# Will this change to a Trainium2 kernel pass its check?

The kernel runs 3 model parts in a row (pythia1b, helium, granmoe) on the 8 cores of one Trainium2 chip. It is written with Tile and Bass and kept as a source tree under src/, which a build step joins into one file. The check builds it, runs it in the instruction-level simulator with the race detector on, and compares the outputs with a reference. The source before the change passes.

## The change

~~~diff
--- a/src/granmoe/plan.py
+++ b/src/granmoe/plan.py
@@ -12,7 +12,7 @@
         self.angle_row = a("tail", 4992, "g_angle_row", [1, 64], BF, (0, 6))
         self.w_o = a("mlp", 36864, "g_w_o", [P, 1024], BF, (8, 10))
         self.keys = [a("hm", 3072 * j, f"g_keys{j}", [P, 24, 64], BF, (8, 9)) for j in range(3)]
-        self.v = [a("early", 32768 + 3072 * j, f"g_v{j}", [P, 24, 64], BF, (9, 10)) for j in range(3)]
+        self.v = [a("early", 20608 + 3072 * j, f"g_v{j}", [P, 24, 64], BF, (9, 10)) for j in range(3)]
         self.kt = a("early", 0, "g_kt", [P, PAIRS, KEYS], BF, (9, 10))
         self.y1 = a("small", 0, "g_y1", [P, K, ROWS], BF, (0, 11))
         self.sq = a("early", 14720, "g_sq", [P, K, ROWS], BF, (10, 10))
--- a/src/pythia1b/plan.py
+++ b/src/pythia1b/plan.py
@@ -48,7 +48,7 @@
         self.y = [a("late", 6144 + 3072 * j, f"y{j}", [P, 8, HALF], BF, (0, 10)) for j in range(2)]
         self.own = [[a("small", 6144 + 768 * (1 - h) + 384 * j, f"own{h}{j}", [P, HALF], BF, (5, 11)) for j in range(2)] for h in range(2)]
         self.seen = a("const", 1824, "seen", [1, 16], BF, (0, 1))
-        self.acc = [a("early", 24576, "acc0", [P, 4, HALF], F32, (10, 10)), a("early", 56320, "acc1", [P, 4, HALF], F32, (6, 6))]
+        self.acc = [a("early", 29824, "acc0", [P, 4, HALF], F32, (10, 10)), a("early", 56320, "acc1", [P, 4, HALF], F32, (6, 6))]
         self.rows = [[a("mlp", 16384 + 4096 * j, f"rows0{j}", [Q, 2, 8, P], BF, (10, 11)) for j in range(2)], a("small", 8448, "rows1", [Q, 2, 1, 256], BF, (6, 11))]
         self.late_rows = k.nc.dram_tensor("late_rows", [Q, 2, 8, 256], BF)
 
--- a/src/schedule.py
+++ b/src/schedule.py
@@ -51,7 +51,7 @@
 def attention_and_late_rows(k):
     p = k.py
     with Section(k) as s:
-        k.stream.run(s, helium_load.gate_up(k, 0))
+        k.stream.run(s, helium_load.gate_up(k, 0) + granmoe_load.projections(k) + helium_load.gate_up(k, 1))
         rest = scores.emit(k, s)
         up.tiles(k, s, LATE, (0,))
         project.turn_values(k, s)
@@ -84,7 +84,6 @@
         up.tiles(k, s, EARLY, (1, 2))
         fold.tile_on_dve(k, s, LATE, 1)
         up.tiles(k, s, EARLY, (3, 4))
-        k.stream.run(s, granmoe_load.projections(k))
     for j in range(2):
         k.x.gather_tiles(p.y[j][:], p.own[LATE][j][:])
 def helium(k):
@@ -92,8 +91,6 @@
     with Section(k) as s:
         last = [(f, *up.product(k, s, EARLY, f)) for f in (5, 6, 7)]
         up.finish(k, s, EARLY, *last[0])
-        wait(k.nc.sync, k.mark["hid", EARLY, 5])
-        k.stream.run(s, helium_load.gate_up(k, 1))
         gains = helium_norm.gains(k, s, 0)
         for one in last[1:]:
             up.finish(k, s, EARLY, *one)
@@ -106,15 +103,14 @@
         for f, made in enumerate(first):
             gate.finish(k, s, f, *made, root)
         gate.tiles(k, s, (3,), root)
+        wait(k.nc.sync, last[-1][-1])
+        k.stream.run(s, helium_load.down(k) + granmoe_load.output(k) + granmoe_load.cache(k, "k"))
     rows.send(k, p.late_rows, p.rows[LATE])
     with Section(k) as s:
         gate.tiles(k, s, (4, 5, 6), root)
         keys.pad(k, s)
-        k.stream.run(s, helium_load.down(k))
-        k.stream.run(s, granmoe_load.output(k))
-        k.stream.run(s, granmoe_load.cache(k, "k"))
+        k.stream.run(s, granmoe_load.cache(k, "v"))
     with Section(k) as s:
-        k.stream.run(s, granmoe_load.cache(k, "v"))
         helium_down.tiles(k, s, range(8))
     k.x.scatter_parts(k.he.recv[0][:], k.he.part[0][:])
     with Section(k) as s:
~~~

## Review

The diff moves regions in the memory plans and pulls weight loads to earlier sections. What does src/schedule.py order before and after the first of the moved loads?

~~~text
$ cat -n src/schedule.py | sed -n '1,80p'
1	from src.common import rows, setup, warm
2	from src.common.exchange import Exchange
3	from src.common.kernel import Kernel
4	from src.common.names import ACT, ENG
5	from src.common.order import Section, wait
6	from src.granmoe import keys, load as granmoe_load, mix as granmoe_mix, norm as granmoe_norm, output, project as granmoe_project
7	from src.granmoe import rotation, scores as granmoe_scores
8	from src.granmoe.plan import Plan as GranmoePlan
9	from src.helium import down as helium_down, fold as helium_fold, gate, load as helium_load, norm as helium_norm
10	from src.helium.config import LAST
11	from src.helium.plan import Plan as HeliumPlan
12	from src.pythia1b import down, fold, load, mix, norm, project, scores, tables, up
13	from src.pythia1b.config import EARLY, LATE
14	from src.pythia1b.plan import Plan as PythiaPlan
15	EVEN, ODD = range(0, 16, 2), range(1, 16, 2)
16	def run(tc, ins, outs):
17	    k = Kernel(tc, ins, outs)
18	    setup.place(k)
19	    k.py, k.he, k.gr = PythiaPlan(k), HeliumPlan(k), GranmoePlan(k)
20	    targets = [*k.py.recv[LATE], *k.py.recv[EARLY], *k.py.y, k.gr.y1, *k.he.recv, k.gr.recv, k.he.rows, *k.py.rows[EARLY]]
21	    with tc.manual_schedule():
22	        setup.early(k)
23	        first_loads(k)
24	        k.x = Exchange(k, [t[:] for t in targets] + [k.py.late_rows[:, :, :, :]], 17)
25	        first_rows(k)
26	        attention_and_late_rows(k)
27	        late_exchange(k)
28	        helium(k)
29	        granmoe(k)
30	        ends(k)
31	        k.x.close()
32	    k.arena.close()
33	def first_loads(k):
34	    with Section(k) as s:
35	        load.rows(k, s)
36	        k.nc.scalar.preload_act_table(ACT.Sqrt)
37	        k.stream.batch(s, k.small[5], load.angles(k) + granmoe_load.angles(k), k.nc.scalar)
38	        k.stream.batch(s, k.small[0], k.vectors[0].loads(), k.nc.sync)
39	        k.stream.batch(s, k.small[1], k.vectors[1].loads(), k.nc.sync)
40	        wait(k.nc.gpsimd, k.mark["x", 2])
41	        s.frees(k.pool.up(k.nc.gpsimd.memset(k.py.seen[:], 0.0)), k.py.seen)
42	def first_rows(k):
43	    load.own_columns(k)
44	    with Section(k) as s:
45	        for name, marks in zip(("w_k", "w_q", "w_v"), (k.stream.run(s, w) for w in load.projections(k))):
46	            for i, mark in enumerate(marks):
47	                k.mark[name, i] = mark
48	        k.stream.run(s, load.weights(k))
49	        vectors, more = norm.emit(k, s)
50	        project.emit(k, s, vectors, more)
51	def attention_and_late_rows(k):
52	    p = k.py
53	    with Section(k) as s:
54	        k.stream.run(s, helium_load.gate_up(k, 0))
55	        rest = scores.emit(k, s)
56	        up.tiles(k, s, LATE, (0,))
57	        project.turn_values(k, s)
58	        for one in rest:
59	            scores.divide(k, s, *one)
60	        up.tiles(k, s, LATE, (1, 2))
61	        mix.turn(k, s, LATE)
62	        up.tiles(k, s, LATE, (3,))
63	        mix.values(k, s, LATE)
64	        up.tiles(k, s, LATE, (4,))
65	        mix.turn(k, s, EARLY)
66	        up.tiles(k, s, LATE, (5,))
67	        mix.values(k, s, EARLY)
68	        up.tiles(k, s, LATE, (6, 7))
69	        s.frees(k.mark["scores"], p.q, p.k)
70	    with Section(k) as s:
71	        tables.residual(k, s)
72	        rotation.spread(k, s)
73	    rotation.emit(k)
74	    for j, which in enumerate((EVEN, ODD)):
75	        with Section(k) as s:
76	            down.tiles(k, s, LATE, which)
77	        k.x.scatter_parts(p.recv[LATE][j][:], p.part[LATE][j][:])
78	def late_exchange(k):
79	    p = k.py
80	    with Section(k) as s:
~~~

Lines 53 to 69 of src/schedule.py are the section that now takes three loads, with scores, up of the late rows and mix of both halves; down of the late rows comes in later sections, lines 74 to 77. What follows in the later sections?

~~~text
$ cat -n src/schedule.py | sed -n '78,157p'
78	def late_exchange(k):
79	    p = k.py
80	    with Section(k) as s:
81	        up.tiles(k, s, EARLY, (0,))
82	        wait(k.nc.vector, k.mark["hid", EARLY, 0])
83	        fold.tile_on_dve(k, s, LATE, 0)
84	        up.tiles(k, s, EARLY, (1, 2))
85	        fold.tile_on_dve(k, s, LATE, 1)
86	        up.tiles(k, s, EARLY, (3, 4))
87	        k.stream.run(s, granmoe_load.projections(k))
88	    for j in range(2):
89	        k.x.gather_tiles(p.y[j][:], p.own[LATE][j][:])
90	def helium(k):
91	    p = k.py
92	    with Section(k) as s:
93	        last = [(f, *up.product(k, s, EARLY, f)) for f in (5, 6, 7)]
94	        up.finish(k, s, EARLY, *last[0])
95	        wait(k.nc.sync, k.mark["hid", EARLY, 5])
96	        k.stream.run(s, helium_load.gate_up(k, 1))
97	        gains = helium_norm.gains(k, s, 0)
98	        for one in last[1:]:
99	            up.finish(k, s, EARLY, *one)
100	        k.nc.scalar.preload_act_table(ACT.Sqrt)
101	        gains += helium_norm.gains(k, s, 1)
102	        total = helium_norm.squares(k, s)
103	        first = [gate.first_products(k, s, gains), *(gate.products(k, s, f) for f in (1, 2))]
104	        rows.turn(k, s, p.own[LATE], (0, 1), p.rows[LATE], p.rows[LATE][:, :, 0])
105	        root = helium_norm.root(k, s, total)
106	        for f, made in enumerate(first):
107	            gate.finish(k, s, f, *made, root)
108	        gate.tiles(k, s, (3,), root)
109	    rows.send(k, p.late_rows, p.rows[LATE])
110	    with Section(k) as s:
111	        gate.tiles(k, s, (4, 5, 6), root)
112	        keys.pad(k, s)
113	        k.stream.run(s, helium_load.down(k))
114	        k.stream.run(s, granmoe_load.output(k))
115	        k.stream.run(s, granmoe_load.cache(k, "k"))
116	    with Section(k) as s:
117	        k.stream.run(s, granmoe_load.cache(k, "v"))
118	        helium_down.tiles(k, s, range(8))
119	    k.x.scatter_parts(k.he.recv[0][:], k.he.part[0][:])
120	    with Section(k) as s:
121	        helium_down.tiles(k, s, range(8, 16))
122	        output.zeros(k, s)
123	def granmoe(k):
124	    p, he = k.py, k.he
125	    with Section(k) as s:
126	        down.tiles(k, s, EARLY, EVEN[:2])
127	        helium_fold.tile(k, s, 0)
128	    k.x.send(k.gr.y1[:], he.own[0][:, LAST], repeat="R p t -> S p R t")
129	    k.x.scatter_parts(he.recv[1][:], he.part[1][:])
130	    with Section(k) as s:
131	        k.nc.scalar.preload_act_table(ACT.Sqrt)
132	        down.tiles(k, s, EARLY, EVEN[2:6])
133	        h, squared = granmoe_norm.rows(k, s)
134	        root = granmoe_norm.root(k, s, squared)
135	        there = granmoe_project.emit(k, s, h, root)
136	        down.tiles(k, s, EARLY, EVEN[6:])
137	    k.x.scatter_parts(p.recv[EARLY][0][:], p.part[EARLY][0][:])
138	    with Section(k) as s:
139	        new, _ = granmoe_project.turn(k, s, there)
140	        down.tiles(k, s, EARLY, ODD[:2])
141	        folded = helium_fold.tile_on_dve(k, s, 1)
142	        down.tiles(k, s, EARLY, ODD[2:4])
143	        rows.turn(k, s, he.own, (0, 1), he.rows, he.rows[:, :, :, 0], folded)
144	        helium_fold.arrived(k, s)
145	    rows.send_tiles(k, he.rows)
146	    with Section(k) as s:
147	        down.tiles(k, s, EARLY, ODD[4:])
148	        folded = fold.tile_on_dve(k, s, EARLY, 0)
149	    k.x.scatter_parts(p.recv[EARLY][1][:], p.part[EARLY][1][:])
150	    with Section(k) as s:
151	        turned = keys.pairs(k, s, range(12))
152	        wait(k.nc.sync, turned[5])
153	        rows.turn(k, s, p.own[EARLY], (0,), p.rows[EARLY][0], p.rows[EARLY][0][:, :, 0], folded)
154	        there = granmoe_scores.emit(k, s, turned)
155	        there = granmoe_mix.turn(k, s, there)
156	    rows.send(k, p.rows[EARLY][0], p.rows[EARLY][0])
157	    out = k.outs[0]
~~~

The schedule lines give order but not placement. How does src/common/order.py wait and free, and what does a Section do at its ends?

~~~text
$ cat -n src/common/order.py | sed -n '1,57p'
1	class Count:
2	    def __init__(self, tc, name):
3	        self.name, self.sem = name, tc.alloc_semaphore(name)
4	        self.n = 0
5	        self.entry = 0
6	        self.seen = {}
7	    def up(self, inst, after=None, by=1):
8	        if after is not None and after[1] > after[0].entry:
9	            inst.wait_op(after[0].sem, after[1] - after[0].entry, "sem-ge")
10	        inst.then_inc(self.sem, by)
11	        self.n += by
12	        return self, self.n
13	def flat(marks):
14	    for mark in marks:
15	        if isinstance(mark, list):
16	            yield from flat(mark)
17	        elif mark is not None:
18	            yield mark
19	def wait(engine, *marks):
20	    for mark in flat(marks):
21	        count, value = mark
22	        if value > count.entry and value > count.seen.get(engine, 0):
23	            engine.wait_ge(count.sem, value - count.entry)
24	            count.seen[engine] = value
25	class Section:
26	    def __init__(self, k):
27	        self.k, self.done, self.last, self.constants = k, {}, {}, {}
28	    def __enter__(self):
29	        for count in self.k.counts:
30	            count.entry = count.n
31	            count.seen = {}
32	        self.guard = self.k.tc.tile_critical(done=self.done)
33	        self.guard.__enter__()
34	        self.banks = {}
35	        self.k.section = self
36	        return self
37	    def frees(self, mark, *tensors):
38	        count, value = mark
39	        assert value > count.entry, "a mark from before this section"
40	        for t in tensors:
41	            before = self.last.get((t.name, count.name))
42	            self.last[t.name, count.name] = (count, max(value, before[1] if before else 0), t)
43	    def __exit__(self, *exc):
44	        if exc[0] is None:
45	            for bank in self.banks.values():
46	                for mark in flat([bank.free]):
47	                    if mark[1] > mark[0].entry:
48	                        self.frees(mark, bank.tensor)
49	            for count, value, t in self.last.values():
50	                self.done.setdefault((count.sem, value - count.entry), []).append(t[:])
51	            for count in self.k.counts:
52	                if count.n > count.entry:
53	                    self.done.setdefault((count.sem, count.n - count.entry), [])
54	            if self.done:
55	                self.done[next(iter(self.done))].extend(t[:] for t in self.constants.values())
56	            self.k.section = None
57	        return self.guard.__exit__(*exc)
~~~

Which offsets, sizes and lifetimes does src/pythia1b/plan.py give to its tiles, acc0 among them?

~~~text
$ cat -n src/pythia1b/plan.py | sed -n '1,53p'
1	from src.common.names import BF, F32, P
2	from src.pythia1b.config import FF_TILES, HALF, K, Q, ROWS
3	class Plan:
4	    def __init__(self, k):
5	        a = k.arena.place
6	        self.w_k = a("early", 0, "w_k", [P, K, 256], BF, (0, 2))
7	        self.w_q = a("early", 8192, "w_q", [P, K, 256], BF, (0, 2))
8	        self.w_v = a("early", 16384, "w_v", [P, K, 256], BF, (0, 2))
9	        self.x = [a("early", 24576 + 4096 * i, f"x{i}", [P, 2048], BF, (0, 1)) for i in range(3)]
10	        self.xt = a("early", 36864, "xt", [P, K, ROWS], BF, (1, 2))
11	        self.ha = a("early", 49152, "ha", [P, K, ROWS + 2], BF, (1, 2))
12	        self.hm = a("hm", 0, "hm", [P, K, ROWS + 2], BF, (1, 6))
13	        self.w_o = a("mlp", 0, "w_o", [P, 2, 2048], BF, (0, 10))
14	        self.w_up = [a("mlp", 8192 * (1 + i), f"w_up{i}", [P, 4, 1024], BF, (0, 6)) for i in range(4)]
15	        self.w_down = [a("mlp", 8192 * (5 + i), f"w_down{i}", [P, 2, 2048], BF, (0, 10)) for i in range(4)]
16	        self.stats = a("att", 14208, "stats", [P, 2, 4, 6], F32, (1, 2))
17	        self.sums = a("att", 14400, "sums", [P, 2], F32, (1, 2))
18	        self.junk = a("att", 5376, "junk", [P, 2048], BF, (1, 1))
19	        self.mv = a("att", 14496, "mv", [P, 2, 3], F32, (1, 2))
20	        self.var = a("att", 14528, "var", [P, 2, 2], F32, (1, 2))
21	        self.split = a("att", 14560, "split", [P, 2, 2, 3], BF, (1, 2))
22	        self.mean = a("part", 6144, "mean_bc", [P, ROWS], F32, (2, 8))
23	        self.root = a("part", 7680, "root_bc", [P, ROWS], F32, (2, 8))
24	        self.tmp = [a("part", 9216 + 1536 * i, f"tmp{i}", [P, ROWS], F32, (2, 2)) for i in range(2)]
25	        self.pre = [a("part", 9216 + 768 * i, f"pre{i}", [P, HALF], F32, (3, 8)) for i in range(4)]
26	        self.folded = a("const", 1632, "folded", [P, 14, 2], F32, (2, 6))
27	        self.up_bias = a("const", 1760, "up_bias", [P, FF_TILES, 2], F32, (2, 6))
28	        self.soft = a("const", 1536, "soft", [Q, 4, 4], F32, (3, 4))
29	        self.bias = a("const", 1600, "bias_od", [P, 2], F32, (0, 11))
30	        self.xc = a("att", 2304, "xc", [P, 3, 256], BF, (1, 6))
31	        self.angle_rows = a("att", 1536, "angle_rows", [Q, 2, P], BF, (0, 1))
32	        self.angles = a("part", 2048, "angles", [Q, 4, 4, 32], BF, (0, 2))
33	        self.xct = a("att", 0, "xct", [P, 2, ROWS], BF, (0, 11))
34	        self.cos = a("att", 3840, "cos", [64, ROWS], BF, (0, 2))
35	        self.sin = a("att", 4608, "sin", [64, ROWS], BF, (0, 2))
36	        self.k = a("att", 5376, "k", [P, 2, ROWS], BF, (2, 4))
37	        self.q = a("att", 6912, "q", [P, 2, ROWS], BF, (2, 4))
38	        self.v = a("att", 8448, "v", [P, 3, 256], BF, (2, 4))
39	        self.vt = a("part", 0, "vt", [P, 2, ROWS], BF, (2, 4))
40	        self.turn = a("att", 9984, "turn", [64, 2, ROWS], F32, (2, 2))
41	        self.p = [a("att", 9984 + 768 * i, f"p{i}", [Q, ROWS], BF, (3, 4)) for i in range(4)]
42	        self.pt = [a("att", 3840, "pt_early", [P, 2, HALF], BF, (4, 4)), a("att", 13056, "pt_late", [P, 3, HALF], BF, (4, 4))]
43	        self.mix = [a("att", 1536, "mix_early", [P, 2, HALF], BF, (4, 10)), a("att", 4608, "mix_late", [P, 2, HALF], BF, (4, 5))]
44	        self.hid = [[a("hid", 3072 * (1 - h) + 384 * f, f"hid{h}{f}", [P, HALF], BF, (4, 5) if h else (6, 10)) for f in range(FF_TILES)] for h in range(2)]
45	        self.part = [[a("part", 3072 * j, f"part{h}{j}", [P, 8, HALF], BF, (5, 6) if h else (10, 11)) for j in range(2)] for h in range(2)]
46	        self.recv = [None, [a("late", 3072 * j, f"recv1{j}", [P, 8, HALF], BF, (0, 6)) for j in range(2)]]
47	        self.recv[0] = [a(*at, f"recv0{j}", [P, 8, HALF], BF, life) for j, (at, life) in enumerate(((("att", 2304), (7, 11)), (("mlp", 24576), (10, 11))))]
48	        self.y = [a("late", 6144 + 3072 * j, f"y{j}", [P, 8, HALF], BF, (0, 10)) for j in range(2)]
49	        self.own = [[a("small", 6144 + 768 * (1 - h) + 384 * j, f"own{h}{j}", [P, HALF], BF, (5, 11)) for j in range(2)] for h in range(2)]
50	        self.seen = a("const", 1824, "seen", [1, 16], BF, (0, 1))
51	        self.acc = [a("early", 24576, "acc0", [P, 4, HALF], F32, (10, 10)), a("early", 56320, "acc1", [P, 4, HALF], F32, (6, 6))]
52	        self.rows = [[a("mlp", 16384 + 4096 * j, f"rows0{j}", [Q, 2, 8, P], BF, (10, 11)) for j in range(2)], a("small", 8448, "rows1", [Q, 2, 1, 256], BF, (6, 11))]
53	        self.late_rows = k.nc.dram_tensor("late_rows", [Q, 2, 8, 256], BF)
~~~

Which offsets, sizes and lifetimes does src/granmoe/plan.py give, g_v among them?

~~~text
$ cat -n src/granmoe/plan.py | sed -n '1,30p'
1	from src.common.names import BF, F32, P
2	from src.granmoe.config import K, KEYS, PAIRS, ROWS
3	class Plan:
4	    def __init__(self, k):
5	        a = k.arena.place
6	        self.w_q = a("tail", 0, "g_w_q", [P, K, P], BF, (0, 10))
7	        self.w_kv = a("tail", 2048, "g_w_kv", [P, K, P], BF, (0, 10))
8	        self.rot = a("tail", 4096, "g_rot", [P, 3, P], BF, (0, 10))
9	        self.sel = a("small", 384, "g_sel", [P, 2, P], BF, (0, 6))
10	        self.swp = a("small", 896, "g_swp", [P, 2, P], BF, (0, 6))
11	        self.angles = a("tail", 4864, "g_angles", [P, 64], BF, (5, 6))
12	        self.angle_row = a("tail", 4992, "g_angle_row", [1, 64], BF, (0, 6))
13	        self.w_o = a("mlp", 36864, "g_w_o", [P, 1024], BF, (8, 10))
14	        self.keys = [a("hm", 3072 * j, f"g_keys{j}", [P, 24, 64], BF, (8, 9)) for j in range(3)]
15	        self.v = [a("early", 32768 + 3072 * j, f"g_v{j}", [P, 24, 64], BF, (9, 10)) for j in range(3)]
16	        self.kt = a("early", 0, "g_kt", [P, PAIRS, KEYS], BF, (9, 10))
17	        self.y1 = a("small", 0, "g_y1", [P, K, ROWS], BF, (0, 11))
18	        self.sq = a("early", 14720, "g_sq", [P, K, ROWS], BF, (10, 10))
19	        self.h = a("early", 15104, "g_h", [P, K, ROWS], BF, (10, 10))
20	        self.root = a("early", 15488, "g_root", [P, ROWS], F32, (10, 10))
21	        self.qkv = a("early", 15584, "g_qkv", [P, 2, ROWS], BF, (10, 10))
22	        self.qb = a("early", 15680, "g_qb", [P, PAIRS * 52], BF, (10, 10))
23	        self.vn = a("early", 16928, "g_vn", [ROWS, 64], BF, (10, 10))
24	        self.p = a("early", 17056, "g_p", [48, KEYS], BF, (10, 10))
25	        self.pt = a("early", 17728, "g_pt", [P, 3, 48], BF, (10, 10))
26	        self.mix = a("early", 18016, "g_mix", [P, ROWS], BF, (10, 10))
27	        self.y2 = a("early", 18112, "g_y2", [P, K, ROWS], BF, (11, 11))
28	        self.rows = a("early", 18496, "g_rows", [ROWS, 1024], BF, (11, 11))
29	        self.soft = a("early", 20544, "g_soft", [48, 4], F32, (10, 10))
30	        self.recv = a("small", 3072, "g_recv", [P, 8, 192], BF, (0, 11))
~~~

Where does src/helium/plan.py place the gate, up and down weights that the change loads earlier?

~~~text
$ cat -n src/helium/plan.py | sed -n '1,22p'
1	from src.common.names import BF, F32, P
2	from src.helium.config import FF, K, PARTS, ROWS
3	class Plan:
4	    def __init__(self, k):
5	        a = k.arena.place
6	        self.w_gate = [a("early", at, f"w_gate{i}", [P, K, PARTS[i][1]], BF, (3, 8)) for i, at in enumerate((0, 32768))]
7	        self.w_up = [a("early", at, f"h_w_up{i}", [P, K, PARTS[i][1]], BF, (3, 8)) for i, at in enumerate((16384, 44544))]
8	        self.w_down = [a("mlp", 8192 * (1 + i), f"h_w_down{i}", [P, 2, 2048], BF, (8, 9)) for i in range(3)]
9	        self.w_down.append(a("mlp", 32768, "h_w_down3", [P, 1, 2048], BF, (8, 9)))
10	        self.g = [a("early", 56320 + 768 * i, f"g{i}", [P, ROWS], F32, (8, 8)) for i in range(2)]
11	        self.u = [a("early", 57856 + 768 * i, f"u{i}", [P, ROWS], F32, (8, 8)) for i in range(2)]
12	        self.root = a("early", 59392, "root", [P, ROWS], F32, (8, 8))
13	        self.sq = [a("att", 11520 + 1536 * i, f"sq{i}", [P, 4, ROWS], BF, (8, 8)) for i in range(2)]
14	        self.acc = [a("part", 0 + 1536 * i, f"h_acc{i}", [P, 2, ROWS], F32, (8, 8)) for i in range(2)]
15	        self.sums = a("small", 11008, "h_sums", [P, ROWS], BF, (8, 8))
16	        self.seen = a("small", 9472, "h_seen", [1, 16], BF, (10, 10))
17	        self.h = [a("att", 5376 + 3072 * j, f"h{j}", [P, 8, ROWS], BF, (8, 8)) for j in range(2)]
18	        self.hid = [a("hid", 384 * f, f"h_hid{f}", [P, ROWS], BF, (8, 9)) for f in range(len(FF))]
19	        self.part = [a("part", 6144 + 3072 * j, f"h_part{j}", [P, 8, ROWS], BF, (9, 10)) for j in range(2)]
20	        self.recv = [a("late", 3072 * j, f"h_recv{j}", [P, 8, ROWS], BF, (9, 11)) for j in range(2)]
21	        self.own = [a("small", 7680 + 384 * j, f"h_own{j}", [P, ROWS], BF, (10, 11)) for j in range(2)]
22	        self.rows = a("mlp", 8192, "h_rows", [96, 2, 2, 8, P], BF, (10, 11))
~~~

The change puts g_v at bytes 20608 to 29824 of early (20608 plus 3 times 3072), inside h_w_up0, and h_w_down0 starts at mlp 8192, where w_up0 of src/pythia1b/plan.py starts. Hazards so far are g_v over h_w_up0, and h_w_down and g_keys over w_up and hm. What does gate.py read and free?

~~~text
$ cat -n src/helium/gate.py | sed -n '1,45p'
1	from src.common.names import ACT, ALU, P
2	from src.common.order import wait
3	from src.helium.config import FF, K, ROWS
4	ORDER = [2 * r + j for j in range(2) for r in range(8)]
5	def step(k, w, f, out, i):
6	    nc, p, n, c = k.nc, k.he, FF[f], ORDER[i]
7	    weights = w[f // 4][:, c, f % 4 * P:f % 4 * P + n]
8	    return nc.tensor.matmul(out, lhsT=weights, rhs=p.h[c % 2][:, c // 2, :], start=i == 0, stop=i == K - 1)
9	def products(k, s, f):
10	    nc, p, n = k.nc, k.he, FF[f]
11	    bank = k.banks.next(s)
12	    wait(nc.tensor, bank.free)
13	    outs = [bank.f[0:n, 0:ROWS], bank.f[0:n, ROWS:2 * ROWS]]
14	    for w, out in zip((p.w_gate, p.w_up), outs):
15	        for i in range(K):
16	            inst = step(k, w, f, out, i)
17	    done = k.pe.up(inst)
18	    s.frees(done, p.w_gate[f // 4], p.w_up[f // 4], *p.h)
19	    return (bank, bank), outs, done
20	def first_products(k, s, gains):
21	    nc, p = k.nc, k.he
22	    banks = [k.banks.next(s) for _ in range(2)]
23	    wait(nc.tensor, *(bank.free for bank in banks))
24	    outs = [bank.f[:, 0:ROWS] for bank in banks]
25	    for i in range(K):
26	        wait(nc.tensor, gains[i])
27	        for w, out in zip((p.w_gate, p.w_up), outs):
28	            inst = step(k, w, 0, out, i)
29	    return banks, outs, k.pe.up(inst)
30	def finish(k, s, f, banks, outs, done, root):
31	    nc, p, n = k.nc, k.he, FF[f]
32	    g, u = p.g[f % 2], p.u[f % 2]
33	    wait(nc.vector, done, root, k.mark.get(("g", f % 2)))
34	    banks[0].free = k.dve.up(nc.vector.tensor_tensor(out=g[0:n], in0=outs[0], in1=p.root[0:n], op=ALU.mult))
35	    wait(nc.scalar, banks[0].free)
36	    b = k.act.up(nc.scalar.activation(out=g[0:n], in_=g[0:n], func=ACT.Silu))
37	    banks[1].free = k.dve.up(nc.vector.tensor_tensor(out=u[0:n], in0=outs[1], in1=p.root[0:n], op=ALU.mult))
38	    wait(nc.vector, b, banks[1].free)
39	    there = k.dve.up(nc.vector.tensor_tensor(out=p.hid[f][0:n], in0=g[0:n], in1=u[0:n], op=ALU.mult))
40	    k.mark["g", f % 2] = there
41	    s.frees(there, p.hid[f], g, u, p.root)
42	    s.frees(b, g)
43	def tiles(k, s, which, root):
44	    for f in which:
45	        finish(k, s, f, *products(k, s, f), root)
~~~

What is the last element of an up.product result, which the new wait on sync uses?

~~~text
$ cat -n src/pythia1b/up.py | sed -n '1,30p'
1	from src.common import matmul
2	from src.common.names import ACT, ALU, P
3	from src.common.order import wait
4	from src.pythia1b import norm
5	from src.pythia1b.config import HALF, K, LATE, columns
6	def product(k, s, half, f):
7	    p = k.py
8	    bank = k.banks.next(s)
9	    first = columns(half).start
10	    n = HALF + 2 if half == LATE else HALF
11	    pairs = [(p.w_up[c // 4][:, c % 4, f * P:(f + 1) * P], p.hm[:, c, first:first + n]) for c in range(K)]
12	    done = matmul.group(k, bank, bank.f[:, 0:n], pairs)
13	    s.frees(done, p.hm, *p.w_up)
14	    return bank, done
15	def finish(k, s, half, f, bank, done):
16	    nc, p = k.nc, k.py
17	    pre, kept, m = p.pre[f % 4], p.folded[:, 6 + f, :], None
18	    if half == LATE:
19	        wait(nc.vector, done)
20	        m = k.dve.up(nc.vector.tensor_tensor(out=kept, in0=bank.f[:, HALF:HALF + 2], in1=p.up_bias[:, f, :], op=ALU.add))
21	        s.frees(m, p.up_bias)
22	    m = norm.centre(k, bank, done, HALF, columns(half), pre, kept[:, 0:1], m, k.mark.get(("pre", f % 4)))
23	    wait(nc.scalar, m)
24	    there = k.act.up(nc.scalar.activation(out=p.hid[half][f][:], in_=pre[:], func=ACT.Gelu_apprx_tanh, bias=kept[:, 1:2], scale=1.0))
25	    k.mark["hid", half, f] = k.mark["pre", f % 4] = there
26	    s.frees(there, p.hid[half][f], pre, p.folded)
27	    s.frees(m, p.mean, p.root, p.folded)
28	def tiles(k, s, half, which):
29	    for f in which:
30	        finish(k, s, half, f, *product(k, s, half, f))
~~~

up.product returns bank and done, so last[-1][-1] is the TensorE mark of product 7, and gate.products frees w_gate and w_up by f // 4. Which lines in src/ touch xt, ha, x tiles, hm, keys, v, kt or acc, that the moved writes now meet earlier?

~~~text
$ grep -rnE '\.(xt|ha|x|hm|keys|v|kt|acc)\b[^.(]' src
src/schedule.py:24:        k.x = Exchange(k, [t[:] for t in targets] + [k.py.late_rows[:, :, :, :]], 17)
src/pythia1b/mix.py:26:        pairs = [(p.v[0:n, j, m * P:(m + 1) * P], p.pt[half][0:n, j, :]) for j, n in key_tiles(half)]
src/pythia1b/mix.py:31:    s.frees(done, p.v, p.pt[half])
src/pythia1b/norm.py:8:        m = k.dve.up(nc.vector.bn_stats(out=p.stats[:, i, c, :], in_=p.x[i][:, 512 * c:512 * c + 512]))
src/pythia1b/norm.py:13:    m = k.act.up(act.activation(out=p.junk[:], in_=p.x[2][:], func=ACT.Copy, accum_out=p.sums[:, 0:1]))
src/pythia1b/norm.py:15:    m = k.act.up(act.activation(out=p.junk[:], in_=p.x[2][:], func=ACT.Square, bias=p.mv[:, 1, 2:3], scale=1.0, accum_out=p.sums[:, 1:2]), after=m)
src/pythia1b/norm.py:22:    pairs = [(bank.b[:, c * P:(c + 1) * P], p.x[i][:, first(c):first(c) + 509:4]) for c in range(8)]
src/pythia1b/norm.py:24:    k.mark["xt", i, h] = evacuate.copy(k, reader, bank, done, p.xt[:, 8 * h:8 * h + 8, i * P:(i + 1) * P], bank.b.rearrange("p (c t) -> p c t", c=8))
src/pythia1b/norm.py:25:    s.frees(bank.free, p.xt)
src/pythia1b/norm.py:34:        s.frees(turned[1], p.x[i])
src/pythia1b/norm.py:37:            for t, at in ((p.ha, 0), (p.hm, 32)):
src/pythia1b/project.py:13:        return k.act.up(engine.activation(out=out[:, c, ALL], in_=p.xt[:, c, :], func=ACT.Copy, scale=k.col(name, c)))
src/pythia1b/project.py:14:    return k.dve.up(nc.vector.tensor_scalar_mul(out[:, c, ALL], p.xt[:, c, :], k.col(name, c)))
src/pythia1b/project.py:23:            inst = nc.tensor.matmul(bank.f[:, 0:N], lhsT=w[:, c, m * P:(m + 1) * P], rhs=p.ha[:, c, :], start=c == 0, stop=c == K - 1)
src/pythia1b/project.py:44:    there = evacuate.copy(k, nc.vector, bank, done, p.v[:].rearrange("p i e -> p (i e)"), bank.b[:, 0:6 * P])
src/pythia1b/project.py:46:    s.frees(there, p.v)
src/pythia1b/project.py:52:    ready = [gain(k, p.ha, "pythia1b_g_a", c, nc.scalar if c in ON_ACT else nc.vector) for c in range(K)]
src/pythia1b/project.py:57:        hm = gain(k, p.hm, "pythia1b_g_m", c, nc.vector)
src/pythia1b/project.py:77:    s.frees(hm, p.xt, p.hm)
src/pythia1b/project.py:78:    s.frees(ready[15], p.xt)
src/pythia1b/project.py:79:    s.frees(ready[14], p.xt)
src/pythia1b/project.py:80:    s.frees(stats[0], *p.x, p.stats)
src/pythia1b/project.py:81:    s.frees(stats[1], p.x[2])
src/pythia1b/project.py:82:    s.frees(v1[1], p.ha, p.w_v)
src/pythia1b/plan.py:9:        self.x = [a("early", 24576 + 4096 * i, f"x{i}", [P, 2048], BF, (0, 1)) for i in range(3)]
src/pythia1b/plan.py:10:        self.xt = a("early", 36864, "xt", [P, K, ROWS], BF, (1, 2))
src/pythia1b/plan.py:11:        self.ha = a("early", 49152, "ha", [P, K, ROWS + 2], BF, (1, 2))
src/pythia1b/plan.py:12:        self.hm = a("hm", 0, "hm", [P, K, ROWS + 2], BF, (1, 6))
src/pythia1b/plan.py:38:        self.v = a("att", 8448, "v", [P, 3, 256], BF, (2, 4))
src/pythia1b/plan.py:51:        self.acc = [a("early", 24576, "acc0", [P, 4, HALF], F32, (10, 10)), a("early", 56320, "acc1", [P, 4, HALF], F32, (6, 6))]
src/pythia1b/fold.py:7:    recv, out, acc = p.recv[half][j], p.own[half][j], p.acc[half]
src/pythia1b/up.py:11:    pairs = [(p.w_up[c // 4][:, c % 4, f * P:(f + 1) * P], p.hm[:, c, first:first + n]) for c in range(K)]
src/pythia1b/up.py:13:    s.frees(done, p.hm, *p.w_up)
src/pythia1b/load.py:7:        k.mark["x", i] = k.stream.batch(s, k.small[2 + i], [(p.x[i], p.x[i][:], x[i * P:(i + 1) * P, :])], k.nc.scalar)
src/pythia1b/load.py:15:        pool.tensor_copy(out=p.xc[:, i, :], in_=p.x[i][:, bass.ds(first, 256)])
src/granmoe/mix.py:22:            v = p.v[j][0:n, 2 * i:2 * i + 2, :].rearrange("p b e -> p (b e)")
src/granmoe/mix.py:34:    s.frees(done, p.pt, *p.v)
src/granmoe/project.py:29:    new = k.stream.load(s, p.v[2], p.v[2][64:65, :, :], p.vn[:])
src/granmoe/project.py:38:        marks.append(count.up(copy(out=p.kt[r, :, 320], in_=src)))
src/granmoe/project.py:39:        s.frees(marks[-1], p.qb, p.kt)
(57 lines in all)
~~~

What do the pages in docs/ say of critical sections and of their waits at entry?

~~~text
$ grep -rnE 'tile_critical|critical section' docs
(library or docs, not printed)
~~~

docs/trainium-docs/programming-models/02-tile.md treats critical sections from line 118 on, first without done and then with it. Which accesses does an entry wait for?

~~~text
$ cat -n docs/trainium-docs/programming-models/02-tile.md | sed -n '112,178p'
(library or docs, not printed)
~~~

For a section with done, 02-tile.md says that Tile orders an instruction of the body behind what was done before to the tensors it touches, that at a body's edges it also orders tensors which alloc_sbuf_tensor_at put on the same bytes under different names, and that the kernel has to list true values. w_gate1 spans early 32768 to 44544 over x2 and xt. Are the frees of x2, xt and ha in src/pythia1b/norm.py true?

~~~text
$ cat -n src/pythia1b/norm.py | sed -n '1,60p'
1	from src.common import evacuate, matmul, setup, transpose, warm
2	from src.common.names import ACT, ALU, P
3	from src.common.order import wait
4	from src.pythia1b.config import EPS, K, ROWS
5	def statistics(k, i):
6	    nc, p = k.nc, k.py
7	    for c in range(4):
8	        m = k.dve.up(nc.vector.bn_stats(out=p.stats[:, i, c, :], in_=p.x[i][:, 512 * c:512 * c + 512]))
9	    return k.dve.up(nc.vector.bn_aggr(out=p.var[:, i, :], in_=p.stats[:, i]), after=m)
10	def statistics_on_act(k, s):
11	    nc, p = k.nc, k.py
12	    act = nc.scalar
13	    m = k.act.up(act.activation(out=p.junk[:], in_=p.x[2][:], func=ACT.Copy, accum_out=p.sums[:, 0:1]))
14	    m = k.act.up(act.activation(out=p.mv[:, 1, 2:3], in_=p.sums[:, 0:1], func=ACT.Copy, scale=-1.0 / 2048), after=m)
15	    m = k.act.up(act.activation(out=p.junk[:], in_=p.x[2][:], func=ACT.Square, bias=p.mv[:, 1, 2:3], scale=1.0, accum_out=p.sums[:, 1:2]), after=m)
16	    s.frees(m, p.junk, p.sums)
17	    return m
18	def turn(k, s, i, h, reader):
19	    nc, p = k.nc, k.py
20	    bank = k.banks.next(s)
21	    first = lambda c: 512 * (2 * h + c // 4) + c % 4
22	    pairs = [(bank.b[:, c * P:(c + 1) * P], p.x[i][:, first(c):first(c) + 509:4]) for c in range(8)]
23	    done = transpose.into(k, bank, pairs, P)
24	    k.mark["xt", i, h] = evacuate.copy(k, reader, bank, done, p.xt[:, 8 * h:8 * h + 8, i * P:(i + 1) * P], bank.b.rearrange("p (c t) -> p c t", c=8))
25	    s.frees(bank.free, p.xt)
26	    return done
27	def emit(k, s):
28	    nc, p = k.nc, k.py
29	    act, dve = nc.scalar, nc.vector
30	    warm.fill(k, s, 20)
31	    statistics(k, 0)
32	    for i in range(3):
33	        turned = [turn(k, s, i, h, dve if i == 2 and h == 0 else act) for h in range(2)]
34	        s.frees(turned[1], p.x[i])
35	        if i == 1:
36	            vectors = k.vectors[0].turn(s)
37	            for t, at in ((p.ha, 0), (p.hm, 32)):
38	                cols = k.vectors[0].cols[:, at:at + 2 * K].rearrange("p (v c) -> p c v", v=2)
39	                more = k.dve.up(dve.tensor_copy(out=t[:, :, ROWS:], in_=cols), after=vectors)
40	                s.frees(more, t)
41	        if i < 2:
42	            warm.fill(k, s, (6, 16)[i])
43	    return vectors, more
44	def root(k, s, first, last):
45	    nc, p = k.nc, k.py
46	    eps = setup.eps_column(k, EPS)
47	    wait(nc.scalar, first)
48	    k.act.up(nc.scalar.activation(out=p.mv[:, 0, 0:2], in_=p.var[:, :, 1], func=ACT.Sqrt, bias=eps, scale=1.0))
49	    rooted = k.act.up(nc.scalar.activation(out=p.mv[:, 0, 2:3], in_=p.sums[:, 1:2], func=ACT.Sqrt, bias=eps, scale=1.0 / 2048), after=last)
50	    nc.scalar.preload_act_table(ACT.Exp)
51	    k.dve.up(nc.vector.tensor_scalar_mul(p.mv[:, 1, 0:2], p.var[:, :, 0], -1.0), after=first)
52	    m = k.dve.up(nc.vector.reciprocal(out=p.mv[:, 0, :], in_=p.mv[:, 0, :]), after=rooted)
53	    m = k.dve.up(nc.vector.tensor_copy(out=p.split[:, :, 0, :], in_=p.mv[:]), after=m)
54	    m = k.dve.up(nc.vector.tensor_tensor(out=p.split[:, :, 1, :], in0=p.mv[:], in1=p.split[:, :, 0, :], op=ALU.subtract), after=m)
55	    s.frees(m, p.var, p.mv, p.split)
56	    return m
57	def spread(k, s, m):
58	    nc, p = k.nc, k.py
59	    marks = []
60	    for v, out, engine in ((1, p.mean, nc.scalar), (0, p.root, nc.scalar)):
~~~

norm.py lines 13 to 17 and 34, with project.py lines 77 to 82, list the ends of x, xt and ha, so those frees answer yes; own_columns reads x[2] on gpsimd outside a section, where Tile orders it. Does the changed kernel pass the check?

## Verdict

1. The change loads gate_up 1 and the granmoe projections in the attention section, w_down, g_w_o and g_keys in the first helium section, g_v in the second; g_v and acc0 move.
2. w_gate1 and h_w_up1 cover early 32768 to 56320, over x2, xt and ha. project.py 77 to 82, with the mark that norm.py 17 returns, and norm.py 34 list the last readers; 02-tile.md says that with done and true listed values Tile orders, at a section's edges, tensors that alloc_sbuf_tensor_at put on the same bytes under different names. Closed.
3. h_w_down, g_w_o and g_keys overwrite w_up and hm in the body that reads them, and Tile adds no wait between instructions of one body. The section edge ordered them before; now wait(sync, last[-1][-1]) does. up.py 12 to 14 make that the TensorE mark of product 7, issued after 5 and 6. This risk weighs most, and it is closed.
4. g_v takes 20608 to 29824 inside h_w_up0 while gate tiles 4 to 6 run. gate.py 7 gives w[f // 4], so they read part 1; products 1 to 3 free part 0 one section earlier. Closed.
5. acc0 takes 29824 to 32896 (4 times 192 times 4 is 3072), from the end of g_v; g_soft ends at 20560. Closed.
6. Sync waits on products that need none of the loads behind it. No cycle was seen. exchange.py was unread, so queue use there stays open but likely harmless.

Forecast: passes.

## The check

~~~text
tile_stack_pythia1b_helium_granmoe.py: 49 modules, 1497 lines
Relative error of output 0 in the simulator: 3.685e-03
Relative error of output 1 in the simulator: 4.546e-03
Relative error of output 2 in the simulator: 4.608e-03
1 passed
~~~

## What the pass rests on

The check passed on the changed kernel, with relative errors of at most 4.608e-03. The weightiest guard was the wait of sync on the TensorE mark of product 7. Does the check fail once that line alone is gone, and with which message?

The line wait(k.nc.sync, last[-1][-1]) holds the loads of h_w_down, g_w_o and g_keys until the up products 5, 6 and 7 of the same body have read w_up and hm. These share bytes: h_w_down0 starts at mlp 8192 like w_up0, and g_keys0 at hm 0 like hm. Tile adds no wait between the instructions of one body, so without the line sync likely starts those loads while TensorE still reads the old tiles. The race detector should then report a write by DMA against a matmul read of w_up or hm.

~~~diff
--- a/src/schedule.py
+++ b/src/schedule.py
@@ -103,7 +103,6 @@
         for f, made in enumerate(first):
             gate.finish(k, s, f, *made, root)
         gate.tiles(k, s, (3,), root)
-        wait(k.nc.sync, last[-1][-1])
         k.stream.run(s, helium_load.down(k) + granmoe_load.output(k) + granmoe_load.cache(k, "k"))
     rows.send(k, p.late_rows, p.rows[LATE])
     with Section(k) as s:
~~~

Data race: the race detector likely names the DMA write of h_w_down0 against TensorE reads of w_up0 in products 5 to 7. A read of conflicting bytes is the less likely message.

~~~text
tile_stack_pythia1b_helium_granmoe.py: 49 modules, 1496 lines
E   concourse.bass_interp.WorkerRaceCondition: Worker process crashed during simulation: 1 (exit code 1), 2 (exit code 1), 3 (exit code 1), 4 (exit code 1), 5 (exit code 1), 6 (exit code 1), 7 (exit code 1), 8 (exit code 1)
E   Worker 1 raised bass_rust.RaceCondition: Single-core race (core 0)
E   WRITE(timed_kernel/h_w_down0_198) without proper synchronization with prior op READ(timed_kernel/w_up0_113) which is PE instruction #623, but this WRITE is only synchronized with PE instructions through #622. The current op is SDMA packets on HWDGE queue of SP (qSPDynamicHW) engines 0,1,2,3,4,5,6,7,8,9,10,11,12,13,14,15 (#44 on engine 0).
E   Prior Instruction I-1566 :  PE Matmult wait:S[act]>=47 out=[dt.float32@bank1_set:[[512, 128], [1, 192]]] in=[dt.bfloat16@timed_kernel/hm_111_set:[[6176, 128], [1, 192]], dt.bfloat16@timed_kernel/w_up0_113_set+640:[[4096, 128], [1, 128]]] start_tensor_calc=True stop_tensor_calc=False tile_size=(128, 128) tile_position=(0, 0)  layer=timed_kernel
E   Current Instruction I-1854 :  SP DMACopy wait:S[pe]>=64 out=[dt.bfloat16@timed_kernel/h_w_down0_198_set:[[4096, 128], [2048, 2], [1, 2048]]] in=[dt.bfloat16@helium_w_down_set:[[2048, 128], [262144, 2], [1, 2048]]] queue=qSPDynamicHW mode=Copy oob_is_err=True cce_op=AluOpType.bypass single_packet=False ant_dge_precooked=True  update:S[lane0]+=16 layer=timed_kernel
E   Prior READ AP: PhysicalAccessPattern(ap=[[4096, 128], [1, 128]], offset=640, dtype=dt.bfloat16, dynamic_ap_info=None, memref='timed_kernel/w_up0_113', memsetref='timed_kernel/w_up0_113_set', shape_register=None, bass_ap=None)
E   Current WRITE AP: PhysicalAccessPattern(ap=[[4096, 128], [2048, 2], [1, 2048]], offset=0, dtype=dt.bfloat16, dynamic_ap_info=None, memref='timed_kernel/h_w_down0_198', memsetref='timed_kernel/h_w_down0_198_set', shape_register=None, bass_ap=None)
E   Shadow view of prior READ:721
E   Shadow view of current WRITE:1031
E   Prior Instruction Traceback:
E     File "test_sim_stack_pythia1b_helium_granmoe.py", line 1161, in test_tile_stack_pythia1b_helium_granmoe
E       _rtest()
E     File "test_sim_stack_pythia1b_helium_granmoe.py", line 867, in test_tile_stack_pythia1b_helium_granmoe
E       _ret = tile_stack_pythia1b_helium_granmoe_kernel(tc, ins, outs)
E     File "src/main.py:15, in tile_stack_pythia1b_helium_granmoe_kernel
E       schedule__run(tc, ins, outs)
E     File "src/schedule.py:28, in schedule__run
E       schedule__helium(k)
E     File "src/schedule.py:92, in schedule__helium
E       last = [(f, *pythia1b_up__product(k, s, pythia1b_config__EARLY, f)) for f in (5, 6, 7)]
E     File "src/pythia1b/up.py:12, in pythia1b_up__product
E       done = common_matmul__group(k, bank, bank.f[:, 0:n], pairs)
E     File "src/common/matmul.py:7, in common_matmul__group
E       inst = nc.tensor.matmul(out, lhsT=left, rhs=right, start=i == 0, stop=i == last)
E   Current Instruction Traceback:
E     File "test_sim_stack_pythia1b_helium_granmoe.py", line 1161, in test_tile_stack_pythia1b_helium_granmoe
E       _rtest()
E     File "test_sim_stack_pythia1b_helium_granmoe.py", line 867, in test_tile_stack_pythia1b_helium_granmoe
E       _ret = tile_stack_pythia1b_helium_granmoe_kernel(tc, ins, outs)
E     File "src/main.py:15, in tile_stack_pythia1b_helium_granmoe_kernel
E       schedule__run(tc, ins, outs)
E     File "src/schedule.py:28, in schedule__run
E       schedule__helium(k)
E     File "src/schedule.py:106, in schedule__helium
E       k.stream.run(s, helium_load__down(k) + granmoe_load__output(k) + granmoe_load__cache(k, "k"))
E     File "src/common/stream.py:23, in run
E       return [self.load(s, tensor, dst, src) for tensor, dst, src in loads]
E     File "src/common/stream.py:14, in load
E       self.last[i] = self.lanes[i].up(queue.dma_start(out=dst, in_=src), by=16)
E   caused by RuntimeError: in instruction I-1854: OpDebugInfo(OpDebugInfoData { op_name: None, tensorizer_id: None, filename: Some("tile_stack_pythia1b_helium_granmoe.py"), lineno: Some(181), bass_funcname: Some("common_stream__Stream.load"), kernel_name: Some("test_tile_stack_pythia1b_helium_granmoe:timed_kernel"), 
E   (The other workers' errors are in this exception's `raised`, and on stderr.)
1 failed
~~~

## Why

In the changed src/schedule.py the first helium section holds both the up products 5 to 7, whose matmuls read w_up and hm, and the sync loads of h_w_down, g_w_o and g_keys onto those bytes. There wait(k.nc.sync, last[-1][-1]) holds the loads behind the TensorE mark of product 7. With that line alone gone, the run ended in RaceCondition: the write of h_w_down0 was synchronized with PE only through instruction 622, while a matmul reading w_up0 was 623. The runs do not isolate the moves of g_v and acc0, the other earlier loads, or the guard of hm. In these versions, the load of h_w_down0 over w_up0 held with the products in an earlier section or with a wait on product 7 in the same one, and raced in the same section without that wait.

Read before the verdict: src/schedule.py:1-80, src/schedule.py:78-157, src/common/order.py:1-57, src/pythia1b/plan.py:1-53, src/granmoe/plan.py:1-30, src/helium/plan.py:1-22, src/helium/gate.py:1-45, src/pythia1b/up.py:1-30, docs/trainium-docs/programming-models/02-tile.md:112-178, src/pythia1b/norm.py:1-60.
